# Will this change to a Trainium2 kernel pass its check?

The kernel runs 3 model parts in a row (bertl, mixerl, mpt1b) on the 8 cores of one Trainium2 chip. It is written with Tile and Bass and kept as a source tree under src/, which a build step joins into one file. The check builds it, runs it in the instruction-level simulator with the race detector on, and compares the outputs with a reference. The source before the change passes.

## The change

~~~diff
--- a/src/bertl/ffn.py
+++ b/src/bertl/ffn.py
@@ -3,11 +3,11 @@
 from src.common.ffn import down_unit, up_unit
 from src.common.tokens import OWN
 from src.common.weave import Done, Need
-def up_part(k, n, h, hid, at, loads=0):
+def up_part(k, n, h, hid, at):
     x, w = k[f"x1_all{n}"], WIDTHS[n] // OWN
     out = hid[:, h, at : at + w, :].rearrange("p i (r q) -> p r i q", q=OWN)
     rhs = lambda j: x[:, :, j, :]
-    return up_unit(k, k["w_up"], h, w * 128, rhs, K_STEPS, out, "p (r i q) -> p r i q", dict(r=8, q=OWN), k["b_up"], loads)
+    return up_unit(k, k["w_up"], h, w * 128, rhs, K_STEPS, out, "p (r i q) -> p r i q", dict(r=8, q=OWN), k["b_up"])
 def down(k, which, t, who):
     hid, part = k[f"hid_{which}"], k[f"part_{which}"]
     return down_unit(k, k["w_down"], lambda j: hid[:, j, t, :], HIDDEN_TILES, 0, part[:, t, :], who)
@@ -23,7 +23,7 @@
             for b in ("hid", "part", "rcv"):
                 k.keep(f"{b}_first", k.buf(f"{b}_first"))
         for h in range(HIDDEN_TILES):
-            yield up_part(k, n, h, k["hid_first"], at, (1, 1, 0)[n])
+            yield up_part(k, n, h, k["hid_first"], at)
         end = at + WIDTHS[n] // OWN
         for t in range(at, end):
             yield down(k, "first", t, "vs")
--- a/src/bertl/loads.py
+++ b/src/bertl/loads.py
@@ -23,6 +23,8 @@
         rows = [Load(t[n * OWN : (n + 1) * OWN, :], own_rows(w["bertl_x"], tile, pid)) for n, tile in enumerate(SEG_TILES[seg])]
         issue(k, rows + [Load(t[SEG_OWN : SEG_OWN + 1, :], w["bertl_b_o"][:].partition_broadcast(1))], nc.gpsimd)
     issue(k, by_rows(k, "w_up", w["bertl_w_up"]) + by_rows(k, "w_down", w["bertl_w_down"]))
+def load_rows_late(k):
+    w = k.ins
     load_rows(k, {"row_bd": w["bertl_b_down"]}, 1)
     load_rows(k, {"row_gm": w["bertl_g_m"], "row_bm": w["bertl_b_m"]})
 
--- a/src/common/ffn.py
+++ b/src/common/ffn.py
@@ -4,12 +4,11 @@
 ACT = mybir.ActivationFunctionType
 def gelu_cost(n):
     return 0.28 + n / 1200
-def up_unit(k, weight, h, n, rhs, steps, out, pattern, sizes, bias=None, loads=0):
+def up_unit(k, weight, h, n, rhs, steps, out, pattern, sizes, bias=None):
     ps = k.banks.single()
     chain(k, ps[:, :n], [(weight[:, j, h * 128 : (h + 1) * 128], rhs(j)) for j in range(steps)])
     src = ps[:, :n].rearrange(pattern, **sizes)
-    gelu = k.nc.scalar.activation(out=out, in_=src, func=ACT.Gelu_apprx_tanh, bias=0.0 if bias is None else bias[:, h : h + 1], scale=1.0)
-    k.stream.push(loads, gelu)
+    k.nc.scalar.activation(out=out, in_=src, func=ACT.Gelu_apprx_tanh, bias=0.0 if bias is None else bias[:, h : h + 1], scale=1.0)
     return Step(pe=mm(steps, n), s=gelu_cost(n), slack=gelu_cost(n))
 def down_unit(k, weight, lhs, steps, column, out, who):
     ps = k.banks.pair()
--- a/src/common/rows.py
+++ b/src/common/rows.py
@@ -1,6 +1,6 @@
-from src.common.stream import Load, issue
+from src.common.stream import Load
 def load_rows(k, vectors, parts=96):
     for name, v in vectors.items():
         t = k.keep(name, k.buf(name))
-        issue(k, [Load(t[:parts, :], v[:].partition_broadcast(parts))])
+        k.stream.add([Load(t[:parts, :], v[:].partition_broadcast(parts))])
 
--- a/src/common/stream.py
+++ b/src/common/stream.py
@@ -2,19 +2,18 @@
 class Load:
     def __init__(self, out, in_):
         self.out, self.in_ = out, in_
-def issue(k, loads, engine=None, after=None):
+def issue(k, loads, engine=None):
     for x in loads:
-        load = (engine or k.nc.sync).dma_start(out=x.out, in_=x.in_)
-        if after is not None:
-            wait_for(k, load, after, "keeps the links free")
+        (engine or k.nc.sync).dma_start(out=x.out, in_=x.in_)
 class Stream:
-    def __init__(self, k):
-        self.k, self.queue = k, []
+    def __init__(self, k, depth=2):
+        self.k, self.depth, self.begun = k, depth, []
     def add(self, loads):
-        self.queue += loads
-    def push(self, n, after=None):
-        issue(self.k, self.queue[:n], after=after)
-        del self.queue[:n]
+        for x in loads:
+            load = self.k.nc.sync.dma_start(out=x.out, in_=x.in_)
+            if len(self.begun) >= self.depth:
+                wait_for(self.k, load, self.begun[-self.depth], "few loads in flight")
+            self.begun.append(load)
 def by_partition(k, name, weight):
     t = k.keep(name, k.buf(name))
     return [Load(t, weight.rearrange("(p j) n -> p j n", p=128))]
--- a/src/mixerl/loads.py
+++ b/src/mixerl/loads.py
@@ -1,18 +1,20 @@
 from concourse import mybir
 from src.common.rows import load_rows
-from src.common.stream import Load, by_rows, issue
+from src.common.stream import Load, by_rows
 from src.common.tokens import OWN, tile_rows
 from src.common.weave import Step
-def load(k):
+def load_up(k):
+    k.stream.add(by_rows(k, "w_cup", k.ins["mixerl_w_c0up"], 4))
+def load_rest(k):
     w = k.ins
     tu = k.keep("w_tu", k.buf("w_tu"))
     view = w["mixerl_w_tu0"]
-    issue(k, [Load(tu[i * OWN : (i + 1) * OWN, :, :], tile_rows(view, i).rearrange("(r q) d -> q r d", q=OWN)) for i in range(6)])
-    issue(k, by_rows(k, "w_td", w["mixerl_w_td0"]))
+    k.stream.add([Load(tu[i * OWN : (i + 1) * OWN, :, :], tile_rows(view, i).rearrange("(r q) d -> q r d", q=OWN)) for i in range(6)])
+    k.stream.add(by_rows(k, "w_td", w["mixerl_w_td0"], 4))
     raw, vec = k.keep("td_raw", k.buf("td_raw")), w["mixerl_b_td0"]
-    issue(k, [Load(raw[:, :256], vec[:512].rearrange("(r q) -> r q", r=2)), Load(raw[:, 256:], vec[512:].rearrange("(r q) -> r q", r=2))])
+    k.stream.add([Load(raw[:, :256], vec[:512].rearrange("(r q) -> r q", r=2)), Load(raw[:, 256:], vec[512:].rearrange("(r q) -> r q", r=2))])
     load_rows(k, {f"row_{r}": w[f"mixerl_{v}"] for r, v in (("gt", "g_t0"), ("bt", "b_t0"), ("bcd", "b_c0down"))})
-    issue(k, by_rows(k, "w_cup", w["mixerl_w_c0up"]) + by_rows(k, "w_cdown", w["mixerl_w_c0down"]))
+    k.stream.add(by_rows(k, "w_cdown", w["mixerl_w_c0down"], 4))
 def prepare(k):
     nc, raw = k.nc, k["td_raw"]
     ps = k.banks.misc((128, 6), mybir.dt.bfloat16)
--- a/src/mpt1b/loads.py
+++ b/src/mpt1b/loads.py
@@ -1,12 +1,11 @@
-from src.common.stream import Load, issue
-def load(k):
-    for name, weight in (("w_pup", k.ins["mpt1b_w_up"]), ("w_pdown", k.ins["mpt1b_w_down"])):
-        view = weight.rearrange("(j p) n -> p j n", p=128)
-        each = view.shape[1] // 8
-        for n in range(4):
-            t = k.keep(f"{name}{n}", k.buf(f"{name}{n}"))
-            loads = [Load(t[:, a : a + each, :], view[:, 2 * n * each + a : 2 * n * each + a + each, :]) for a in (0, each)]
-            issue(k, loads) if name == "w_pup" else k.stream.add(loads)
+from src.common.stream import Load
+def load(k, name, weight):
+    view = k.ins[weight].rearrange("(j p) n -> p j n", p=128)
+    steps, n = view.shape[1] // 4, view.shape[2]
+    for x in range(4):
+        t = k.keep(f"{name}{x}", k.buf(f"{name}{x}"))
+        for j in range(steps):
+            k.stream.add([Load(t[:, j, a : a + 1024], view[:, x * steps + j, a : a + 1024]) for a in range(0, n, 1024)])
 class Parts:
     def __init__(self, k, name, n, steps):
         self.parts, self.each = [k[f"{name}{x}"] for x in range(n)], steps // n
--- a/src/schedule.py
+++ b/src/schedule.py
@@ -20,6 +20,9 @@
     yield mloads.prepare(k)
     yield Idle("v")
     yield fold.fold(k)
+def late_loads(k):
+    yield Need("x1_3")
+    ploads.load(k, "w_pdown", "mpt1b_w_down")
 def outputs(k):
     y0, y1 = k.outs[0], k.outs[1]
     pieces = (("hx_sent", 0, 1, 2), ("m_crit_sent", 1, 0, 2), ("m_crit_sent", 2, 512, 1))
@@ -43,10 +46,12 @@
         warmer = Warmer(k)
         warmer.emit(9)
         bloads.load_late(k)
-        mloads.load(k)
-        ploads.load(k)
+        mloads.load_up(k)
+        ploads.load(k, "w_pup", "mpt1b_w_up")
+        bloads.load_rows_late(k)
+        mloads.load_rest(k)
         Weaver(warmer).run([
-            spine(k), tail(k), norm_m.rest(k), channel_ffn.finish(k, "rest"), outputs(k), mlp.finish(k),
+            spine(k), tail(k), norm_m.rest(k), channel_ffn.finish(k, "rest"), outputs(k), mlp.finish(k), late_loads(k),
             oproj.lane(k, 0), softmax.lane(k), scores.lane(k), oproj.lane(k, 1), channel_ffn.lane(k, "crit"),
             channel_norm.residual(k), side_work(k), pfold.lane(k), bffn.lane_first(k), qkv.lane(k), bffn.lane_rest(k),
             channel_ffn.lane(k, "rest"), mlp.lane(k),
~~~

## Review

The change moves weight loads into a depth-limited stream. Which files make up src/, and how large is the tree to search?

~~~text
$ wc -l src/*
    1 src/NAME
   18 src/bertl/config.py
   43 src/bertl/ffn.py
   20 src/bertl/inputs.py
   27 src/bertl/loads.py
    4 src/bertl/mix.py
   32 src/bertl/norm_m.py
   43 src/bertl/oproj.py
   54 src/bertl/plan.py
   51 src/bertl/qkv.py
   31 src/bertl/scores.py
   36 src/bertl/softmax.py
  206 src/build.py
   45 src/common/arena.py
   13 src/common/banks.py
   17 src/common/columns.py
   27 src/common/consts.py
   35 src/common/exchange.py
   27 src/common/ffn.py
    8 src/common/flip.py
   11 src/common/mm.py
   19 src/common/norm.py
    4 src/common/order.py
   19 src/common/outputs.py
   29 src/common/program.py
   27 src/common/reduce.py
   12 src/common/routes.py
    5 src/common/rows.py
   26 src/common/stream.py
   13 src/common/tokens.py
   14 src/common/warm.py
   67 src/common/weave.py
   10 src/main.py
   38 src/mixerl/channel_ffn.py
   28 src/mixerl/channel_norm.py
    7 src/mixerl/config.py
   15 src/mixerl/fold.py
   22 src/mixerl/loads.py
   38 src/mixerl/plan.py
   28 src/mixerl/token_mix.py
   12 src/mixerl/token_norm.py
    7 src/mpt1b/config.py
   13 src/mpt1b/fold.py
   15 src/mpt1b/loads.py
   31 src/mpt1b/mlp.py
   17 src/mpt1b/norm.py
   14 src/mpt1b/plan.py
   16 src/plan.py
   53 src/schedule.py
 1348 total
~~~

The list showed src/common/arena.py with 45 lines, likely the placement of buffers. How does the arena place tiles?

~~~text
$ cat -n src/common/arena.py | sed -n '1,45p'
1	from dataclasses import dataclass
2	from concourse import mybir
3	BF16, F32 = mybir.dt.bfloat16, mybir.dt.float32
4	ALIGN = 32
5	LIMIT = 206 * 1024
6	@dataclass(frozen=True)
7	class Buf:
8	    shape: tuple
9	    first: str
10	    last: str
11	    dtype: object = BF16
12	    slots: int = 1
13	    @property
14	    def slot_bytes(self):
15	        n = 2 if self.dtype == BF16 else 4
16	        for d in self.shape[1:]:
17	            n *= d
18	        return -(-n // ALIGN) * ALIGN
19	def place(buffers, moments, limit=LIMIT):
20	    when = {m: i for i, m in enumerate(moments)}
21	    span = {n: (when[b.first], when[b.last]) for n, b in buffers.items()}
22	    size = {n: b.slot_bytes * b.slots for n, b in buffers.items()}
23	    placed = {}
24	    for n in sorted(buffers, key=lambda n: (-(span[n][1] - span[n][0]), -size[n], n)):
25	        a, z = span[n]
26	        assert a <= z, f"{n} ends before it begins"
27	        taken = sorted((o, o + size[m]) for m, o in placed.items() if span[m][0] <= z and a <= span[m][1])
28	        at = 0
29	        for lo, hi in taken:
30	            if at + size[n] <= lo:
31	                break
32	            at = max(at, hi)
33	        assert at + size[n] <= limit, f"no room for {n}: {size[n]} bytes at {at}"
34	        placed[n] = at
35	    return placed
36	class Arena:
37	    def __init__(self, k, buffers, moments):
38	        self.buffers, self.at = buffers, place(buffers, moments)
39	        self.pool = k.stack.enter_context(k.tc.sbuf_pool(name="arena", bufs=1))
40	        self.made = 0
41	    def tile(self, name, slot=0):
42	        b = self.buffers[name]
43	        assert 0 <= slot < b.slots, (name, slot)
44	        self.made += 1
45	        return self.pool.tile(list(b.shape), b.dtype, offset=self.at[name] + slot * b.slot_bytes, name=f"{name}_{self.made}")
~~~

Those lines showed that buffers can share bytes when their moments in the plan do not overlap, and that tiles are placed at explicit offsets. Which moments do the buffers of src/mpt1b/plan.py span?

~~~text
$ cat -n src/mpt1b/plan.py | sed -n '1,14p'
1	from src.common.arena import Buf
2	from src.mpt1b.config import CHUNKS, ROWS, WIDTH
3	BUFFERS = {
4	    **{f"w_pup{n}": Buf((128, 4, 1024), "load", "end" if n < 2 else "mffn") for n in range(4)},
5	    **{f"w_pdown{n}": Buf((128, 2, 2048), "ffn5", "end") for n in range(4)},
6	    "n3": Buf((ROWS, 1024), "mffn", "mffn"),
7	    "n3T": Buf((128, 8, ROWS), "mffn", "p.up"),
8	    "n3_all": Buf((128, 8, 8, ROWS), "chan", "p.down"),
9	    "hid3T": Buf((128, 8, 2, 128), "p.up", "p.down"),
10	    "part3": Buf((128, CHUNKS, 2, WIDTH), "p.down", "end"),
11	    "rcv3": Buf((128, CHUNKS, 2, WIDTH), "mffn", "end"),
12	    "y2": Buf((ROWS, WIDTH), "p.down", "end", slots=CHUNKS),
13	    "y2_all": Buf((128, 2, WIDTH), "p.up", "end", slots=CHUNKS),
14	}
~~~

The list showed src/plan.py with 16 lines. What is the order of moments there?

~~~text
$ cat -n src/plan.py | sed -n '1,16p'
1	from src.bertl.plan import BUFFERS as BERTL
2	from src.common.arena import F32, Buf
3	from src.common.consts import WIDE
4	from src.mixerl.plan import BUFFERS as MIXERL
5	from src.mpt1b.plan import BUFFERS as MPT1B
6	MOMENTS = ("load", "proj", "att", "oproj", "ffn", "ffn5", "norm", "tok", "chan", "mffn", "p.up", "p.down", "end")
7	SHARED = {
8	    "eye": Buf((128, 128), "load", "end"),
9	    "picks": Buf((128, 2 * WIDE), "load", "end"),
10	    "ones": Buf((1, 128), "load", "end"),
11	    "eye_ones": Buf((81, 80), "load", "end"),
12	    "minus_half": Buf((128, 1), "load", "end", F32),
13	    "bn_stats": Buf((128, 2, 6), "load", "end", F32, slots=4),
14	    "bn_mv": Buf((128, 4), "load", "end", F32, slots=4),
15	}
16	BUFFERS = {**SHARED, **BERTL, **MIXERL, **MPT1B}
~~~

For each buffer, place takes the first gap left by the buffers already placed whose moments overlap its own. Which moments do the buffers of src/bertl/plan.py span?

~~~text
$ cat -n src/bertl/plan.py | sed -n '1,54p'
1	from src.bertl.config import HEAD, HEADS, SEG, SEG_OWN, WIDTHS
2	from src.common.arena import F32, Buf
3	A, Z = "att", "oproj"
4	BUFFERS = {
5	    "x0": Buf((128, 5, 1024), "load", "proj"),
6	    "x1": Buf((128, 5, 1024), "load", "proj"),
7	    "xT": Buf((128, 8, 2 * SEG), "load", "proj"),
8	    "zeros": Buf((128, 512), "load", "end"),
9	    "w_q": Buf((128, 8, 128), "load", "proj"),
10	    "w_k": Buf((128, 8, 128), "load", "proj"),
11	    "w_v": Buf((128, 8, 128), "load", "proj"),
12	    "rows_a": Buf((16, 128), "load", "proj"),
13	    "rows_b": Buf((96, 128), "load", "proj"),
14	    "cols_a": Buf((128, 16), "load", "end", F32),
15	    "cols_b": Buf((128, 96), "load", "end", F32),
16	    "b_q8": Buf((128, 1), "load", "proj", F32),
17	    "qT": Buf((128, SEG), "proj", Z, slots=2),
18	    "kT": Buf((128, SEG), "proj", Z, slots=2),
19	    "qA": Buf((128, HEADS, SEG), "proj", Z, slots=2),
20	    "kA": Buf((128, HEADS, SEG), "proj", Z, slots=2),
21	    "vA": Buf((128, 5, HEADS, HEAD + 1), "proj", Z, slots=2),
22	    "mx": Buf((128, 5, HEADS, 2), "proj", Z, F32, slots=2),
23	    "mx1": Buf((128, 5, HEADS), "proj", Z, F32, slots=2),
24	    "negm": Buf((128, 5, HEADS), "proj", Z, slots=2),
25	    "pT": Buf((128, 5, SEG), "proj", Z, slots=2),
26	    "rsum": Buf((128, 3, HEADS), "proj", Z, F32, slots=4),
27	    "mix": Buf((128, 5, HEADS, HEAD), "proj", "ffn", slots=2),
28	    "mixR": Buf((SEG_OWN, 8, 128), "load", "ffn", slots=2),
29	    "mixT": Buf((128, 8, SEG_OWN), A, "ffn", slots=2),
30	    "w_o": Buf((128, 8, 1024), "load", "ffn"),
31	    "x_own": Buf((SEG_OWN + 1, 1024), "load", "ffn", slots=2),
32	    "n1": Buf((SEG_OWN, 1024), A, "ffn", slots=2),
33	    "x1_tmp": Buf((128, 8, SEG_OWN), A, "ffn", F32),
34	    **{f"x1T{n}": Buf((128, 8, w), A, "mffn" if n == 3 else "norm") for n, w in enumerate(WIDTHS)},
35	    "x1c": Buf((128, 8, 96), A, "norm"),
36	    **{f"x1_all{n}": Buf((128, 8, 8, w), A, "chan" if n == 3 else "ffn") for n, w in enumerate(WIDTHS)},
37	    "w_up": Buf((128, 8, 512), "load", "chan"),
38	    "w_down": Buf((128, 4, 1024), "load", "chan"),
39	    "row_bd": Buf((1, 1024), "load", "mffn"),
40	    "hid_first": Buf((128, 4, 6, 128), "ffn", "ffn"),
41	    "part_first": Buf((128, 6, 1024), "ffn", "norm"),
42	    "rcv_first": Buf((128, 6, 1024), "att", "norm"),
43	    "hid_rest": Buf((128, 4, 4, 128), "norm", "chan"),
44	    "part_rest": Buf((128, 4, 1024), "norm", "chan"),
45	    "rcv_rest": Buf((128, 4, 1024), "ffn5", "mffn"),
46	    "n2_first": Buf((96, 1024), "norm", "norm", F32),
47	    "n2_rest": Buf((64, 1024), "chan", "mffn", F32),
48	    "y0_first": Buf((96, 1024), "norm", "end"),
49	    "y0_rest": Buf((64, 1024), "chan", "end"),
50	    "y0_all_first": Buf((128, 6, 1024), "tok", "end"),
51	    "y0_all_rest": Buf((128, 4, 1024), "mffn", "end"),
52	    "row_gm": Buf((128, 1024), "load", "mffn"),
53	    "row_bm": Buf((128, 1024), "load", "mffn"),
54	}
~~~

w_pdown spans ffn5 to end. The hazards to work through are: w_pdown bytes shared with x1_all, hid_first, w_o or mix when the tile opens at x1_3; SP order; depth waits. The event x1_3 gates late_loads in the change, which did not show who sets it. Does src/bertl/oproj.py set it, and after which reads of w_o, mixT, x_own and x1_tmp?

~~~text
$ cat -n src/bertl/oproj.py | sed -n '1,43p'
1	from concourse import mybir
2	from src.bertl.config import EPS, K_STEPS, PARTS, SEG_OWN, WIDTHS
3	from src.common import norm
4	from src.common.exchange import to_all
5	from src.common.flip import flip
6	from src.common.mm import chain_steps
7	from src.common.tokens import OWN
8	from src.common.weave import Done, Need, Step
9	ALU = mybir.AluOpType
10	N = SEG_OWN
11	def column(c):
12	    return c.unsqueeze(2).broadcast_to([128, K_STEPS, N])
13	def lane(k, seg):
14	    nc = k.nc
15	    yield Need(f"mix{seg}")
16	    mixT, w_o, own = k.buf("mixT", seg), k["w_o"], k[f"x_own{seg}"]
17	    ps = flip(k, k[f"mixR{seg}"].rearrange("p r f -> p (r f)"), N)
18	    nc.vector.tensor_tensor(out=mixT, in0=ps, in1=column(k["b_v"]), op=ALU.add)
19	    yield Step(pe=0.4, v=0.85)
20	    acc = k.banks.pair()
21	    for h in range(2):
22	        cols = slice(h * 512, (h + 1) * 512)
23	        pairs = [(k.consts.eye_ones, own[:, cols])] + [(mixT[:, j, :], w_o[:, j, cols]) for j in range(K_STEPS)]
24	        yield from chain_steps(k, acc[:N, h, :], pairs, 512, 3)
25	    v, n1 = acc[:N, :, :].rearrange("p h c -> p (h c)"), k.buf("n1", seg)
26	    norm.normalize(k, n1, v, *norm.stats(k, v, N, EPS))
27	    yield Step(v=3.8)
28	    ps, tmp = flip(k, n1, N), k.buf("x1_tmp")
29	    nc.vector.tensor_tensor(out=tmp, in0=ps, in1=column(k["g_a"]), op=ALU.mult)
30	    for n, (part_seg, a, z) in enumerate(PARTS):
31	        if part_seg == seg:
32	            yield from share(k, n, tmp[:, :, a * OWN : z * OWN], WIDTHS[n])
33	def share(k, n, scaled, width):
34	    x1T, every = (k.keep(f"{b}{n}", k.buf(f"{b}{n}")) for b in ("x1T", "x1_all"))
35	    k.nc.vector.tensor_tensor(out=x1T, in0=scaled, in1=k["b_a"].unsqueeze(2).broadcast_to([128, K_STEPS, width]), op=ALU.add)
36	    yield Step(pe=0.2, v=0.9)
37	    to_all(k, every.rearrange("p r j t -> p r (j t)"), x1T.rearrange("p j t -> p (j t)"), stream=f"x1_{n % 2}")
38	    yield Done(f"x1_{n}", 2.6, 1.2 + width * 0.075)
39	    if n < 3:
40	        x1c = k.keep("x1c", k.buf("x1c")) if n == 0 else k["x1c"]
41	        at = sum(WIDTHS[:n])
42	        k.nc.gpsimd.tensor_copy(out=x1c[:, :, at : at + width], in_=x1T)
43	        yield Done(f"x1c{n}", 1.5)
~~~

The arena lines showed pool.tile called with an explicit offset, without showing how Tile treats overlapping tiles. What do the pages say of pools, tile release and offsets?

~~~text
$ grep -rnE 'offset|manual_schedule|manual_dep|released?\b|deadlock' docs
(library or docs, not printed)
~~~

x1_3 is set in share, src/bertl/oproj.py line 38, right after the to_all send; x1_all0 to x1_all2 are read by up_part. The search pointed to docs/trainium-docs/programming-models/02-tile.md lines 46 to 65. What do they rule about overlapping tiles and a tile whose bytes a later tile has taken?

~~~text
$ cat -n docs/trainium-docs/programming-models/02-tile.md | sed -n '44,110p'
(library or docs, not printed)
~~~

The Tile page says that a tile's first write waits for the last use of tiles written earlier on its bytes, so tiles on the bytes of w_pdown that are first written after x1_3 are one way to a cycle. What are PARTS, WIDTHS, SEG_OWN and the step counts, and who else calls up_unit or waits for x1_3?

~~~text
$ grep -rnE '^[A-Z_, 0-9]+ = |up_unit\(|\.push\(|x1_3|Need\("(x1_|w_pup|first_done|hx_sent|mix)|w_p(up|down)' src
src/mpt1b/config.py:1:SPLIT = ("core_a", "core_b", "hbm")
src/mpt1b/config.py:2:SHARDS = {"mpt1b_w_up": (None, SPLIT), "mpt1b_w_down": (SPLIT, None)}
src/mpt1b/config.py:3:EPS = 1e-5
src/mpt1b/config.py:4:ROWS = 32
src/mpt1b/config.py:5:HIDDEN_TILES = 8
src/mpt1b/config.py:6:K_STEPS = 8
src/mpt1b/config.py:7:CHUNKS, WIDTH = 4, 512
src/mpt1b/mlp.py:11:    yield Need("w_pup")
src/mpt1b/mlp.py:13:    w_up, w_down = Parts(k, "w_pup", 2, K_STEPS), Parts(k, "w_pdown", 4, HIDDEN_TILES)
src/mpt1b/mlp.py:16:        yield up_unit(k, w_up, h, 256, lambda j: every[:, :, j, :], K_STEPS, out, "p (r i q) -> p r i q", dict(r=8, q=16))
src/mpt1b/plan.py:3:BUFFERS = {
src/mpt1b/plan.py:4:    **{f"w_pup{n}": Buf((128, 4, 1024), "load", "end" if n < 2 else "mffn") for n in range(4)},
src/mpt1b/plan.py:5:    **{f"w_pdown{n}": Buf((128, 2, 2048), "ffn5", "end") for n in range(4)},
src/mpt1b/fold.py:3:ALU = mybir.AluOpType
src/mpt1b/fold.py:5:    yield Need("x1_0")
src/mpt1b/fold.py:8:        w, v = k[f"w_pup{j // each}"][:, j % each, :], k[f"w_pup{2 + j // each}"][:, j % each, :]
src/mpt1b/fold.py:13:    yield Done("w_pup")
src/mpt1b/loads.py:3:    for name, weight in (("w_pup", k.ins["mpt1b_w_up"]), ("w_pdown", k.ins["mpt1b_w_down"])):
src/mpt1b/loads.py:9:            issue(k, loads) if name == "w_pup" else k.stream.add(loads)
src/bertl/norm_m.py:13:    yield Need("first_done")
src/bertl/config.py:2:SPLIT = ("core_a", "core_b", "hbm")
src/bertl/config.py:3:SHARDS = {
src/bertl/config.py:8:D = 1024
src/bertl/config.py:9:K_STEPS = D // P
src/bertl/config.py:10:HEADS = 2
src/bertl/config.py:11:HEAD = 64
src/bertl/config.py:12:SEG = 640
src/bertl/config.py:13:SEG_OWN = 5 * OWN
src/bertl/config.py:14:SCALE = 0.125
src/bertl/config.py:15:EPS = 1e-5
src/bertl/config.py:16:HIDDEN_TILES = 4
src/bertl/config.py:17:PARTS = ((0, 0, 3), (0, 3, 5), (1, 0, 1), (1, 1, 5))
src/bertl/config.py:18:WIDTHS = tuple((z - a) * OWN for _, a, z in PARTS)
src/bertl/plan.py:3:A, Z = "att", "oproj"
src/bertl/plan.py:4:BUFFERS = {
src/bertl/ffn.py:10:    return up_unit(k, k["w_up"], h, w * 128, rhs, K_STEPS, out, "p (r i q) -> p r i q", dict(r=8, q=OWN), k["b_up"], loads)
src/bertl/ffn.py:34:    yield Need("x1_3")
src/bertl/scores.py:4:ALU, AXIS = mybir.AluOpType, mybir.AxisListType
src/bertl/scores.py:5:HALF = SEG // 2
src/bertl/softmax.py:5:ALU, ACT = mybir.AluOpType, mybir.ActivationFunctionType
(98 lines in all)
~~~

PARTS makes x1_3 the last share of segment 1, and the counts for the pushes that the change removes stand at src/bertl/ffn.py line 26; the push itself is in up_unit of src/common/ffn.py. The lines read of docs/trainium-docs/programming-models/02-tile.md ended at 110; lines 112 to 120 follow. When may a DMA of SP or Activation take a completion semaphore again?

~~~text
$ cat -n docs/trainium-docs/programming-models/02-tile.md | sed -n '112,121p'
(library or docs, not printed)
~~~

hid_first ends at ffn, so it may share bytes with w_pdown, and the question is whether its first write comes before the w_pdown loads in trace order. The side_work lane stands before lane_first, and in side_work the schedule puts fold.fold after prepare and an Idle("v"). How many Steps with what PE time does src/mixerl/fold.py take, and does it read w_cup, which the change loads in another order?

~~~text
$ cat -n src/mixerl/fold.py | sed -n '1,15p'
1	from concourse import mybir
2	from src.common.mm import chain
3	from src.common.weave import Step
4	from src.mixerl.config import HIDDEN_TILES, K_STEPS
5	ALU = mybir.AluOpType
6	def fold(k):
7	    nc, w, g, b = k.nc, k["w_cup"], k["g_c"], k.buf("b_c16")
8	    nc.vector.tensor_copy(out=b, in_=k["b_c"])
9	    ps, total = k.banks.misc(), k.keep("b_fold", k.buf("b_fold"))
10	    for h in range(HIDDEN_TILES):
11	        chain(k, ps[:, h : h + 1], [(w[:, j, h * 128 : (h + 1) * 128], b[:, j : j + 1]) for j in range(K_STEPS)])
12	    nc.vector.tensor_tensor(out=total, in0=ps[:, :HIDDEN_TILES], in1=k["b_cup"], op=ALU.add)
13	    for j in range(K_STEPS):
14	        nc.vector.tensor_scalar(out=w[:, j, :], in0=w[:, j, :], scalar1=g[:, j : j + 1], scalar2=None, op0=ALU.mult)
15	    return Step(pe=1.2, v=2.5)
~~~

fold holds PE for 1.2; by default, the page says, the engine starts a DMA after the previous DMA on the same completion semaphore has finished. The open point is hid_first, first written in lane_first. Which events do the lanes listed ahead of lane_first wait for, so that they cannot hold PE until x1_3?

~~~text
$ grep -rnE 'yield Need\(' src
src/mpt1b/norm.py:7:    yield Need("y1_crit")
src/mpt1b/mlp.py:10:    yield Need("n3")
src/mpt1b/mlp.py:11:    yield Need("w_pup")
src/mpt1b/mlp.py:25:        yield Need(f"p{c}")
src/mpt1b/fold.py:5:    yield Need("x1_0")
src/bertl/norm_m.py:12:    yield Need("x1c2")
src/bertl/norm_m.py:13:    yield Need("first_done")
src/bertl/norm_m.py:18:        yield Need(f"b_first{n}")
src/bertl/norm_m.py:23:    yield Need("b_rest0")
src/bertl/norm_m.py:29:    yield Need("h2_crit")
src/bertl/ffn.py:21:        yield Need(f"x1_{n}")
src/bertl/ffn.py:34:    yield Need("x1_3")
src/bertl/ffn.py:35:    yield Need("b_first2")
src/bertl/ffn.py:42:    yield Need("delta_sent")
src/bertl/scores.py:8:        yield Need(f"qk{seg}")
src/bertl/softmax.py:9:        yield Need(f"max{seg}")
src/bertl/softmax.py:14:        yield Need(f"v{seg}")
src/bertl/oproj.py:15:    yield Need(f"mix{seg}")
src/schedule.py:18:    yield Need("x1_0")
src/schedule.py:27:        yield Need(event)
src/schedule.py:31:    yield Need("y0_rest")
src/schedule.py:32:    yield Need("n3_sent")
src/schedule.py:33:    yield Need("m_rest_sent")
src/schedule.py:37:    yield Need("y1_rest")
src/mixerl/channel_ffn.py:9:    yield Need(f"h2_{which}")
src/mixerl/channel_ffn.py:28:    yield Need("x2")
src/mixerl/channel_ffn.py:29:    yield Need(f"m_{which}{0 if which == 'crit' else z - a - 1}")
src/mixerl/channel_ffn.py:33:            yield Need(f"m_{which}{t}")
src/mixerl/channel_norm.py:9:    yield Need("delta")
src/mixerl/channel_norm.py:23:    yield Need("h2_crit")
src/mixerl/token_mix.py:9:    yield Need("hx")
~~~

Oproj must finish segment 1 before x1_3. The placement offsets were not worked out. Does the check confirm that the changed kernel passes?

## Verdict

1. The change moves load order on SP, lets a load wait for the load two before it, and writes w_pdown at x1_3 instead of at the gelu pushes (counts at src/bertl/ffn.py line 26).
2. Shared bytes: w_pdown lives ffn5 to end (src/mpt1b/plan.py line 5), so tiles that end by ffn may share its bytes. Tile makes its first write wait for the last use of tiles written earlier on the same bytes. One way to a cycle is such a tile first written after x1_3. x1_all0 to x1_all2, mixT, n1 and x1_tmp are written in oproj before x1_3 (PARTS). td_raw is written by a load. hid_first needs lane_first to begin: x1_0 comes before x1_3, the network time after Done x1_3 alone is 1.2 + 64 * 0.075 = 6.0 plus lag 2.6, and fold holds PE 1.2. Closed without offsets, which were not worked out.
3. SP order: the other early loads of bertl and mpt1b open tiles of moment load, which share no bytes with each other. Depth waits and the eight completion semaphores look back at earlier DMAs. No cycle was found.
4. Values: the slices of w_pup (4 steps) and w_pdown (2 steps, two halves) cover the same rows as before; folds and readers follow the loads in trace order.

Forecast: passes.

## The check

~~~text
tile_stack_bertl_mixerl_mpt1b.py: 47 modules, 1196 lines
Relative error of output 0 in the simulator: 3.813e-03
Relative error of output 1 in the simulator: 5.069e-03
Relative error of output 2 in the simulator: 5.803e-03
1 passed
~~~

## What the pass rests on

The check printed 1 passed with errors of 3.8e-03, 5.1e-03 and 5.8e-03, so the changed kernel passes this check. The pass likely rests most on the place of the w_pdown loads after x1_3 in trace order. Does an earlier place stop the build?

Need("x1_3") in late_loads puts the first write of the w_pdown tiles after the attention tiles that end at ffn, such as mix, mixR and n1, which likely lie on the same arena bytes. Tile makes a later first write wait for the last use of earlier tiles on its bytes. With the loads traced at the start, n1 or mix should wait for the last read of w_pdown in mlp, which itself needs n1 through x1, so the build should find a cycle.

~~~diff
--- a/src/schedule.py
+++ b/src/schedule.py
@@ -21,7 +21,7 @@
     yield Idle("v")
     yield fold.fold(k)
 def late_loads(k):
-    yield Need("x1_3")
+    yield Idle("v")
     ploads.load(k, "w_pdown", "mpt1b_w_down")
 def outputs(k):
     y0, y1 = k.outs[0], k.outs[1]
~~~

Likely a deadlock at the build: Tile's scheduler should report that instructions or tile slots wait on each other, naming a tile that ends by ffn, likely mix, mixR or n1, against a w_pdown tile.

~~~text
tile_stack_bertl_mixerl_mpt1b.py: 47 modules, 1196 lines
E   concourse.bass_interp.DeadlockException: Deadlock detected!
E   Tile single_399 (needed by I-401, InstMatmult from src/bertl/scores.py:28) is waiting for a slot of tag 'single' (without tag= or offset=, a tile's tag is its name) of pool 'singles' (bufs=2); all of that tag's slots are held by single_385, single_386.
E   Tile w_pdown0_37_245 (needed by I-246, InstDMACopy from src/common/stream.py:13) is waiting for a slot of tag 'offset=76704 bytes=8192 bufs=1 align_bytes=32' of pool 'arena' (bufs=1); live tiles on the bytes of that tag's free slots: w_o_17_165.
E   If the tiles on a line above must be live at the same time, raise bufs= for their tag or give some of them another tag.
E   If tiles on the same bytes must be live at the same time, give one of them other bytes, for example with offset= or a larger ring window.
Core 0 deadlocked waiting for tile slot single_399 (space=PSUM, bytes=262144, tag=Some("single_singles_101")) in I-401
Core 0 deadlocked waiting for tile slot w_pdown0_37_245 (space=SB, bytes=1048576, tag=Some("offset=76704 bytes=8192 bufs=1 align_bytes=32_arena_95")) in I-246
(cores stuck: [0]; every core's waits and its program are in check.log)
1 failed
~~~

## Why

In src/schedule.py, Need("x1_3") holds the w_pdown loads back until x1_3, which share in src/bertl/oproj.py sets after segment 1's reads of w_o (line 23) are traced. 02-tile.md states that tiles placed with offset= may overlap, and that Tile delays the first write of such a tile to after the last use of tiles written earlier on the same bytes. With Idle("v") instead, Tile's scheduler deadlocked at the build: w_pdown0 (I-246) waited for bytes on which w_o was live, and a PSUM tile for scores.py line 28 (I-401) waited too. The printed message shows neither the links that close the cycle nor a wait of n1 or mix, and no run isolates the depth waits.

In these runs, w_pdown loads traced after x1_0 (source before the change) or x1_3 (version that passed) built; traced behind Idle("v"), they deadlocked.

Read before the verdict: src/common/arena.py:1-45, src/mpt1b/plan.py:1-14, src/plan.py:1-16, src/bertl/plan.py:1-54, src/bertl/oproj.py:1-43, docs/trainium-docs/programming-models/02-tile.md:44-110, docs/trainium-docs/programming-models/02-tile.md:112-121, src/mixerl/fold.py:1-15.
